# Will this change to a Trainium2 kernel pass its check?

The kernel runs 3 model parts in a row (w2v, aftf, olmo1) on the 8 cores of one Trainium2 chip. It is written with Tile and Bass and kept as a source tree under src/, which a build step joins into one file. The check builds it, runs it in the instruction-level simulator with the race detector on, and compares the outputs with a reference. The source before the change passes.

## The change

~~~diff
--- a/src/aftf/load.py
+++ b/src/aftf/load.py
@@ -1,24 +1,28 @@
 from src.aftf.config import BA, BK, BM, BQ, BUP, BV, GA, GM
+from src.common import vectors
+from src.common.section import section
 from src.common.stream import blocked, folded
-def vectors(K):
-    i, t, loads = K.ins, K.A["vec2_b"], []
-    for name, c, n in (("g_a", GA, 8), ("b_a", BA, 8), ("b_q", BQ, 1), ("b_k", BK, 1), ("b_v", BV, 1), ("g_m", GM, 8), ("b_m", BM, 8)):
-        loads.append((t, t[:, c : c + n], i["aftf_" + name][:].rearrange("(p k) -> p k", k=n)))
-    loads.append((t, t[:, BUP : BUP + 4], i["aftf_b_mup"][:].rearrange("(j p) -> p j", p=128), "by elements"))
-    loads.append((K.A["bkrow"], K.A["bkrow"][:, :], i["aftf_b_k"][:].unsqueeze(0)))
-    for n, src in (("bo2", "b_o"), ("bd2", "b_mdown")):
-        loads.append((K.A[n], K.A[n][:, :], i["aftf_" + src][:].unsqueeze(0).broadcast_to([64, 1024])))
-    return loads
-def cast(K):
-    K.nc.gpsimd.tensor_copy(K.A["vec2"][:, 0:39], K.A["vec2_b"][:, 0:39])
+ROW = {"g_a": 0, "b_a": 1024, "g_m": 2048, "b_m": 3072, "b_mup": 4096, "b_q": 4608, "b_k": 4736, "b_v": 4864}
+COLUMNS = ((GA, 0, 8, 8), (BA, 1024, 8, 8), (GM, 2048, 8, 8), (BM, 3072, 8, 8), (BUP, 4096, 1, 4), (BQ, 4608, 1, 1), (BK, 4736, 1, 1), (BV, 4864, 1, 1))
+def rows(K):
+    return [vectors.row(K, "rows2", "aftf_" + n, c) for n, c in ROW.items()]
+def columns(K):
+    nc, a = K.nc, K.A
+    with section(K, "vectors_aftf") as s:
+        ps, c = a.bank(5)[:, 0:39], ROW["b_k"]
+        s.dve.wait(s.pe.tick(vectors.flip(K, ps, a["rows2"], COLUMNS)))
+        nc.vector.tensor_copy(a["bkrow"][:, :], a["rows2"][:, c : c + 128])
+        s.dve.tick(nc.vector.tensor_copy(a["vec2"][:, 0:39], ps))
+        s.last(s.pe, a["rows2"], a["ones"])
+        s.last(s.dve, a["rows2"], a["bkrow"], a["vec2"], a.pair[2])
+def after(K):
+    return [(K.A[n], K.A[n][:, :], K.ins["aftf_" + src][:].unsqueeze(0).broadcast_to([64, 1024])) for n, src in (("bo2", "b_o"), ("bd2", "b_mdown"))]
 def positions(K):
     return [blocked(K, "pos", "aftf_pos")]
 def early(K):
-    return [
-        *(folded(K, f"w{n}2", "aftf_w_" + n) for n in "kvq"),
-        folded(K, "wup2", "aftf_w_mup"),
-        blocked(K, "wdn2", "aftf_w_mdown"),
-    ]
+    return [folded(K, f"w{n}2", "aftf_w_" + n) for n in "kvq"]
+def mlp(K):
+    return [folded(K, "wup2", "aftf_w_mup"), blocked(K, "wdn2", "aftf_w_mdown")]
 def late(K):
     return [blocked(K, "wo2", "aftf_w_o")]
 
--- a/src/aftf/plan.py
+++ b/src/aftf/plan.py
@@ -1,13 +1,13 @@
 from src.common.types import BF16, F32
 KB = 1024
 PLAN = {
-    "pos": (42 * KB, (128, 4, 512), BF16, 0, 9),
+    "pos": (42 * KB, (128, 4, 512), BF16, 6, 9),
     "nearT": (156 * KB + 256, (128, 1280), BF16, 0, 10),
-    "wq2": (22 * KB, (128, 8, 128), BF16, 5, 10),
-    "wk2": (24 * KB, (128, 8, 128), BF16, 5, 10),
-    "wv2": (20 * KB, (128, 8, 128), BF16, 5, 10),
-    "wup2": (26 * KB, (128, 8, 512), BF16, 5, 14),
-    "wdn2": (34 * KB, (128, 4, 1024), BF16, 5, 14),
+    "wq2": (22 * KB, (128, 8, 128), BF16, 8, 10),
+    "wk2": (24 * KB, (128, 8, 128), BF16, 8, 10),
+    "wv2": (20 * KB, (128, 8, 128), BF16, 8, 10),
+    "wup2": (26 * KB, (128, 8, 512), BF16, 8, 14),
+    "wdn2": (34 * KB, (128, 4, 1024), BF16, 8, 14),
     "wo2": (70 * KB, (128, 8, 1024), BF16, 8, 12),
     "x1_s": (123 * KB + 512, (128, 8, 64), BF16, 8, 10),
     "x1_d": (135 * KB, (128, 8, 512), BF16, 7, 10),
@@ -30,7 +30,7 @@
     "bo2": (199 * KB, (64, 1024), BF16, 5, 8),
     "bd2": (201 * KB, (64, 1024), BF16, 5, 15),
     "vec2": (197 * KB + 160, (128, 40), F32, 0, 15),
-    "vec2_b": (198 * KB, (128, 40), BF16, 0, 7),
+    "rows2": (32 * KB + 256, (1, 4992), BF16, 1, 7),
     "stg2": (197 * KB + 512, (128, 3, 16), F32, 4, 15),
     "negmax": (198 * KB + 512, (128, 8), F32, 0, 10),
     "bkrow": (198 * KB + 128, (1, 128), BF16, 0, 10),
--- a/src/common/mlp.py
+++ b/src/common/mlp.py
@@ -28,7 +28,7 @@
             s.last(s.act, hid, a[p.vec], a.pair[3])
             banks.give(s.act.tick(nc.scalar.activation(out=out, in_=ps, func=ACTF.Gelu_apprx_tanh, bias=b)))
             yield
-def down(K, s, p, banks, tiles):
+def down(K, s, p, banks, tiles, dve=True):
     nc, a, T = K.nc, K.A, p.T
     w, hid = a[p.wdn], a[p.hid]
     s.pe.wait(*banks.emptied[-1:])
@@ -37,18 +37,18 @@
             ps = banks.take(nr * T)
             for k in range(4):
                 mm = nc.tensor.matmul(ps, lhsT=w[:, k, 128 * j : 128 * j + 128], rhs=hid[:, k, r0 * T : r0 * T + nr * T], start=k == 0, stop=k == 3)
-            e, copy = ((s.dve, nc.vector.tensor_copy), (s.act, nc.scalar.copy))[banks.i % 2]
+            e, copy = (s.dve, nc.vector.tensor_copy) if dve and banks.i % 2 == 0 else (s.act, nc.scalar.copy)
             e.wait(s.pe.tick(mm))
             out = a[f"{p.ps}{j // 4}"]
             s.last(s.pe, w, hid)
             s.last(e, out, a.pair[3])
             banks.give(e.tick(copy(out[:, r0 : r0 + nr, T * (j % 4) : T * (j % 4) + T], ps.rearrange("p (s t) -> p s t", t=T))))
             yield
-def run(K, p, ups=(), downs=(), loads=()):
+def run(K, p, ups=(), downs=(), loads=(), dve=True):
     a = K.A
     with section(K, f"mlp_{p.hid}_{len(ups)}{len(downs)}") as s:
         banks = Banks(K, s)
-        for steps in (up(K, s, p, banks, ups), down(K, s, p, banks, downs)):
+        for steps in (up(K, s, p, banks, ups), down(K, s, p, banks, downs, dve)):
             for _ in steps:
                 if banks.i == 1:
                     K.stream.put(K, s, loads, (s.pe, 1))
--- a/src/common/warm.py
+++ b/src/common/warm.py
@@ -1,9 +1,11 @@
 from src.common.section import section
+def matmuls(K, ps, n):
+    ident = K.A["ident"]
+    for _ in range(n):
+        step = K.nc.tensor.matmul(ps, lhsT=ident[:, :], rhs=ident[:, :].unsqueeze(1).broadcast_to([128, 4, 128]), start=True, stop=True)
+    return step
 def run(K, n):
     with section(K, "warm") as s:
-        ident = K.A["ident"]
-        for _ in range(n):
-            step = K.nc.tensor.matmul(K.A.bank(7)[:, 0:128], lhsT=ident[:, :], rhs=ident[:, :], start=True, stop=True)
-        s.pe.tick(step)
-        s.last(s.pe, ident, K.A.pair[3])
+        s.pe.tick(matmuls(K, K.A.bank(7), n))
+        s.last(s.pe, K.A["ident"], K.A.pair[3])
 
--- a/src/schedule.py
+++ b/src/schedule.py
@@ -28,39 +28,39 @@
     load_(K, "first", load.first(K))
     load.entered(K)
     consts.make(K)
+    load_(K, "late_rows", load.late_rows(K))
     K.read_rank()
     load_(K, "kept", load.kept(K) + load.after(K))
     with exchange.round_of(K, 6, "h0_1", "mixA_d", "mixB_d", "hA_d", "pA_d0", "pA_d1"):
         w2v_enter.run(K)
         gather(K, "h0_1", "h0_s")
-        load.late_columns(K)
-        both = attend.Attend(K, (w2v.A, w2v.B))
-        attend.steps(K, both, 12, qkv.Rest(K, load.second(K)))
+        both, dense = attend.Attend(K, (w2v.A, w2v.B)), qkv.Dense(K)
+        attend.steps(K, both, 12, qkv.Rest(K, load.project(K)))
         scatter(K, "mixA_d", "mixA_s")
-        attend.steps(K, both, 5, kept=attend.FLIPS)
-        project.matmuls(K, A, olmo1_load.vectors(K) + olmo1_load.gate_up(K, "up00", "up01"))
+        attend.steps(K, both, 5, dense, kept=attend.FLIPS)
+        project.matmuls(K, A, load.up(K) + aftf_load.rows(K) + olmo1_load.vectors(K) + olmo1_load.gate_up(K, "up00"))
         project.statistics(K, A)
         project.norm(K, A)
         project.columns(K, A)
         gather(K, "hA_d", "hA_s")
         project.bias(K, A)
         olmo1_load.cast(K)
-        attend.steps(K, both, 7)
+        attend.steps(K, both, 7, dense)
         scatter(K, "mixB_d", "mixB_s")
         tables.load(K, ACTF.Gelu_apprx_tanh)
+        mlp.run(K, A, range(4), loads=load.down(K) + olmo1_load.gate_up(K, "up01", "gate00") + aftf_load.positions(K) + aftf_load.after(K))
         fold = olmo1_fold.Fold(K, 0)
         olmo1_fold.steps(K, fold, 8)
-        mlp.run(K, A, range(4), loads=load.third(K) + olmo1_load.gate_up(K, "gate00", "gate01") + aftf_load.positions(K) + aftf_load.early(K) + aftf_load.vectors(K))
-        mlp.run(K, A, downs=range(4))
+        mlp.run(K, A, downs=range(4), dve=False)
         scatter(K, "pA_d0", "pA_s0")
-        mlp.run(K, A, downs=range(4, 8))
+        mlp.run(K, A, downs=range(4, 8), dve=False)
         pA = scatter(K, "pA_d1", "pA_s1", later=True)
         project.matmuls(K, B)
         project.statistics(K, B)
+        aftf_load.columns(K)
         pA()
-        aftf_load.cast(K)
     with exchange.round_of(K, 5, "x1_d", "hB_d", "mix2_d", "h2_d0", "h2_d1"):
-        finish.run(K, A, ("stg2", 0), olmo1_load.gate_up(K, "up11"))
+        finish.run(K, A, ("stg2", 0), olmo1_load.gate_up(K, "gate01") + aftf_load.early(K))
         enter.run(K, a["yA"])
         project.columns(K, aftf_groups.ENTER)
         x1 = gather(K, "x1_d", "x1_s", later=True)
@@ -73,11 +73,11 @@
         near.flip(K)
         olmo1_fold.steps(K, fold, 4)
         warm.run(K, 20)
-        mix.run(K, aftf_load.late(K))
+        mix.run(K, aftf_load.late(K) + aftf_load.mlp(K))
         scatter(K, "mix2_d", "mix2_s")
         olmo1_fold.steps(K, fold)
         mlp.run(K, B, (0, 1))
-        project.matmuls(K, P, olmo1_load.gate_up(K, "up10", "gate10"))
+        project.matmuls(K, P, olmo1_load.gate_up(K, "up10", "up11", "gate10"))
         project.statistics(K, P)
         project.norm(K, P)
         mlp.run(K, B, (2,))
--- a/src/w2v/attend.py
+++ b/src/w2v/attend.py
@@ -26,9 +26,11 @@
         if 0 <= i - 4 < n:
             self.copied.append(copy(K, s, self.todo[i - 4], i - 4, *self.flipped[i - 4]))
         if rest:
-            rest.step(s, i)
+            rest.go(s, i, 0)
         if i < n:
             self.exps.append(weigh(K, s, self.todo[i], i, self.exps[-2:-1], [m for m, _ in self.flipped[i - 4 : i - 3]]))
+        if rest:
+            rest.go(s, i, 1)
         if 0 <= i - 3 < n:
             self.flipped.append(flip(K, s, i - 3, FLIPS[(i - 3) % 2], self.scaled[i - 3], self.copied[-2:-1]))
         if 0 <= i - 1 < n:
--- a/src/w2v/enter.py
+++ b/src/w2v/enter.py
@@ -1,42 +1,44 @@
-from src.common import norms, vectors
+from src.common import norms, vectors, warm
 from src.common.section import section
 from src.common.types import ACTF, ALU
 from src.w2v import qkv
 from src.w2v.config import D, EPS
-from src.w2v.load import BA, EARLY_COLUMNS, GA
+from src.w2v.load import BA, EARLY_COLUMNS, GA, LATE_COLUMNS
 ROWS, X = 80, 5
 GROUPS = ((0, 1), (2, 3), (4,))
 def run(K):
     nc, a, st = K.nc, K.A, K.A["st1"]
     with section(K, "enter_w2v") as s:
-        columns = s.pe.tick(vectors.flip(K, a.bank(7)[:, 0:18], a["rows0"], EARLY_COLUMNS))
+        early, late = a.bank(7)[:, 0:18], a.bank(7)[:, 32:53]
+        vectors.flip(K, early, a["rows0"], EARLY_COLUMNS)
+        columns = s.pe.tick(vectors.flip(K, late, a["rows1"], LATE_COLUMNS))
+        warm.matmuls(K, a.bank(6), 9)
         sums = [sums_of(K, s, t) for t in (3, 4)]
         for t in (0, 1):
             ready = norms.stats(s, nc, a[f"xt{t}"], st[:, t, :])
         for t in (0, 1):
             ready = norms.mean_var(s, nc, st[:, t, :], ready)
-        ready = {0: norms.rstd(s, nc, st[:, 0:2, :], EPS, a["power"][:, 0:2], ready)}
-        two = norms.mean_var(s, nc, st[:, 2, :], norms.stats(s, nc, a["xt2"], st[:, 2, :]))
-        norms.moments(s, nc, st[:, 3, :], D, sums[0])
-        ready[1] = norms.rstd(s, nc, st[:, 2:4, :], EPS, a["power"][:, 0:2], (s.dve, s.dve.n))
-        flipped = [flip(K, s, t, normalize(K, s, t, ready[0])) for t in (0, 1)]
+        first = norms.rstd(s, nc, st[:, 0:2, :], EPS, a["power"][:, 0:2], ready)
+        norms.mean_var(s, nc, st[:, 2, :], norms.stats(s, nc, a["xt2"], st[:, 2, :]))
+        flipped = [flip(K, s, t, normalize(K, s, t, first)) for t in (0, 1)]
         s.dve.wait(columns)
-        s.act.wait(s.dve.tick(nc.vector.tensor_copy(a["vec0"][:, :], a.bank(7)[:, 0:18])))
+        nc.vector.tensor_copy(a["vec1"][:, 0:21], late)
+        s.act.wait(s.dve.tick(nc.vector.tensor_copy(a["vec0"][:, :], early)))
         sc = st[0:ROWS, X, :]
         rows = norms.stats(s, nc, a["xe1"], sc)
         rows = norms.rstd(s, nc, sc, EPS, a["power"][0:ROWS, 0:1], norms.mean_var(s, nc, sc, rows))
         done = {0: emptied(K, s, 0, flipped[-1])}
-        ready[2] = norms.rstd(s, nc, st[:, 4:5, :], EPS, a["power"][:, 0:1], norms.moments(s, nc, st[:, 4, :], D, sums[1]))
-        keys, asked = keys_of(K, s, 0, done[0]), queries_of(K, s, 0)
-        taken = biased(K, s, 0, keys)
+        second = norms.rstd(s, nc, st[:, 2:4, :], EPS, a["power"][:, 0:2], norms.moments(s, nc, st[:, 3, :], D, sums[0]))
         s.dve.wait(rows)
         x = s.dve.tick(norms.normalize(nc, a["xe1"][:, :], a["xe1"][:, :], sc))
+        third = norms.rstd(s, nc, st[:, 4:5, :], EPS, a["power"][:, 0:1], norms.moments(s, nc, st[:, 4, :], D, sums[1]))
+        keys = keys_of(K, s, 0, done[0])
         sent = row_columns(K, s, x)
-        flipped = [flip(K, s, t, normalize(K, s, t, ready[1])) for t in (2, 3)]
+        taken, asked = biased(K, s, 0, keys), queries_of(K, s, 0)
+        flipped = [flip(K, s, t, normalize(K, s, t, second)) for t in (2, 3)]
         stored = [values_of(K, s, t, 6, sent[0]) for t in (0, 1)]
-        last = normalize(K, s, 4, ready[2])
+        last, asked = normalize(K, s, 4, third), asking(K, s, 0, asked)
         done[1] = emptied(K, s, 1, flipped[-1])
-        asked = asking(K, s, 0, asked)
         stored = qkv.valued(K, s, s.act, 0, 2, a.bank(6)[:, 0:256], stored[-1])
         flipped = flip(K, s, 4, last, *done[0])
         keys, more = keys_of(K, s, 1, [taken, *done[1]]), queries_of(K, s, 1, asked)
@@ -48,10 +50,11 @@
         biased(K, s, 2, keys)
         asking(K, s, 2, more)
         qkv.valued(K, s, s.dve, 4, 1, a.bank(6)[:, 0:128], values_of(K, s, 4, 6, stored))
-        s.last(s.pe, a["rows0"], a["ones"], a["ident"], a["xe1"], a["h0_0"], *(a[f"w{n}1"] for n in "qkv"), *(a[f"xt{t}"] for t in range(5)))
+        s.last(s.pe, a["rows0"], a["rows1"], a["ones"], a["ident"], a["xe1"], a["h0_0"], *(a[f"w{n}1"] for n in "qkv"), *(a[f"xt{t}"] for t in range(5)))
         s.last(s.pool, st, a["power"])
         for e in (s.act, s.dve):
             s.last(e, a["h0_0"], a["vec0"], st, *a.pair)
+        s.last(s.dve, a["vec1"])
         s.last(s.act, a["sq"], a["xt3"], a["xt4"])
 def sums_of(K, s, t):
     x, junk, sc = K.A[f"xt{t}"], K.A["sq"][:, 2 * (t % 2) : 2 * (t % 2) + 2, :], K.A["st1"][:, t, :]
--- a/src/w2v/load.py
+++ b/src/w2v/load.py
@@ -1,6 +1,5 @@
 from concourse import bass
 from src.common import vectors
-from src.common.section import section
 from src.common.stream import blocked, folded
 from src.w2v.config import A, B, rows
 GA, BA, BQ, BK = 0, 8, 16, 17
@@ -14,17 +13,14 @@
     t = [(xt[t], xt[t][:, :], x[128 * t : 128 * t + 128, :]) for t in range(5)]
     v = {n: vectors.row(K, "rows0", "w2v_" + n, c) for n, c in EARLY.items()}
     w = {n: folded(K, f"w{n}1", "w2v_w_" + n) for n in "kqv"}
-    return [*t[0:2], v["g_a"], v["b_a"], v["b_k"], v["b_q"], *t[2:4], w["k"], w["q"], w["v"], t[4]]
+    return [*t[0:4], v["g_a"], v["b_a"], v["b_k"], v["b_q"], t[4], w["k"], w["q"], w["v"]]
 def entered(K):
     nc, x, xe = K.nc, K.ins["w2v_x"], K.A["xe1"]
     rank = nc.scalar.partition_id()
     nc.scalar.dma_start(out=xe[0:64, :], in_=x[bass.ds(rank * 64 + 640, 64), :])
     nc.scalar.dma_start(out=xe[64:80, :], in_=x[bass.ds(rank * 16 + 1152, 16), :])
-    for n, c in LATE.items():
-        _, dst, src = vectors.row(K, "rows1", "w2v_" + n, c)
-        nc.scalar.dma_start(out=dst, in_=src)
-    _, dst, src = vectors.row(K, "bo1", "w2v_b_o", 0)
-    nc.scalar.dma_start(out=dst, in_=src)
+def late_rows(K):
+    return [vectors.row(K, "rows1", "w2v_" + n, c) for n, c in LATE.items()] + [vectors.row(K, "bo1", "w2v_b_o", 0)]
 def kept(K):
     out = []
     for g in (A, B):
@@ -34,15 +30,10 @@
     return out
 def after(K):
     return [(K.A["bd1"], K.A["bd1"][:, :], K.ins["w2v_b_down"][:].unsqueeze(0).broadcast_to([96, 1024]))]
-def second(K):
-    return [blocked(K, "wo1", "w2v_w_o"), folded(K, "wup1", "w2v_w_up")]
-def third(K):
+def project(K):
+    return [blocked(K, "wo1", "w2v_w_o")]
+def up(K):
+    return [folded(K, "wup1", "w2v_w_up")]
+def down(K):
     return [blocked(K, "wdn1", "w2v_w_down")]
-def late_columns(K):
-    with section(K, "vectors_w2v") as s:
-        ps = K.A.bank(7)[:, 0:21]
-        s.dve.wait(s.pe.tick(vectors.flip(K, ps, K.A["rows1"], LATE_COLUMNS)))
-        s.dve.tick(K.nc.vector.tensor_copy(K.A["vec1"][:, 0:21], ps))
-        s.last(s.pe, K.A["rows1"], K.A["ones"])
-        s.last(s.dve, K.A["vec1"], K.A.pair[3])
 
--- a/src/w2v/qkv.py
+++ b/src/w2v/qkv.py
@@ -1,3 +1,4 @@
+from src.common import warm
 from src.common.types import ACTF, ALU
 from src.w2v.config import BLOCK
 from src.w2v.load import BK, BQ
@@ -27,55 +28,78 @@
 def parity(cols, odd):
     return cols.rearrange("p (i two) -> p i two", two=2)[:, :, odd]
 class Rest:
-    STEPS = {3: "keys", 4: "more", 5: "values", 6: "queries_b0", 7: "more_values", 8: "flip_values", 9: "queries_b1"}
+    CHUNKS = {2: (1, 1), 3: (2, 1), 4: (1, 0), 5: (1, 1), 6: (1, 1), 7: (1, 1), 8: (1, 1), 9: (1, 1), 10: (1, 1)}
     def __init__(self, K, loads):
-        self.K, self.h0, self.h1, self.marks, self.loads = K, K.A["h0_0"], K.A["h0_1"], [], loads
-    def step(self, s, i):
-        s.pe.wait(*self.marks)
-        if i in self.STEPS:
-            self.s = s
-            self.marks.append(getattr(self, self.STEPS[i])(self.K.A.bank(7)))
+        self.K, self.h0, self.h1, self.marks, self.loads, self.ps = K, K.A["h0_0"], K.A["h0_1"], [], loads, K.A.bank(7)
+        self.pieces = self.all()
+    def go(self, s, i, place):
+        self.s = s
+        if not place:
+            s.pe.wait(*self.marks)
+        n = self.CHUNKS.get(i, (0, 0))[place]
+        for _ in range(n):
+            next(self.pieces)
+        if n:
             s.last(s.pe, self.h0, self.h1, *(self.K.A[f"w{n}1"] for n in "qkv"))
-            s.last(self.marks[-1][0], self.K.A.pair[3])
-    def project(self, ps, w, cols):
-        return self.s.pe.tick(features(self.K, ps, w, cols))
-    def keys(self, ps):
-        full = self.project(ps, "wk1", lambda k: self.h1[:, :, 80 * k : 80 * k + 64])
-        self.K.stream.put(self.K, self.s, self.loads, full)
-        return biased(self.K, self.s, BLOCK, 512, ps, full)
-    def more(self, ps):
-        K, s, kT, b = self.K, self.s, self.K.A["kT"], self.K.A["vec0"][:, BK : BK + 1]
-        self.project(ps[:, 0:128], "wk1", lambda k: self.h1[:, :, 80 * k + 64 : 80 * k + 80])
-        full = self.project(ps[:, 128:320], "wq1", lambda k: self.some(k, 1))
-        s.dve.wait(full)
+            s.last(s.act, self.K.A.pair[3])
+            s.last(s.dve, self.K.A.pair[3])
+    def project(self, ps, w, cols, by):
+        self.s.pe.wait(*self.marks)
+        for k in range(8):
+            step = self.K.nc.tensor.matmul(ps, lhsT=self.K.A[w][:, k, :], rhs=cols(k), start=k == 0, stop=k == 7)
+            if k < 7 and k % by == by - 1:
+                yield
+        self.full = self.s.pe.tick(step)
+    def all(self):
+        K, ps, h0, h1, kT, b = self.K, self.ps, self.h0, self.h1, self.K.A["kT"], self.K.A["vec0"][:, BK : BK + 1]
+        first, rest = (lambda k: h1[:, :, 80 * k : 80 * k + 64]), (lambda k: h1[:, :, 80 * k + 64 : 80 * k + 80])
+        yield from self.project(ps, "wk1", first, 2)
+        K.stream.put(K, self.s, self.loads, self.full)
+        self.marks.append(biased(K, self.s, BLOCK, 512, ps, self.full))
+        yield
+        yield from self.project(ps[:, 0:128], "wk1", rest, 8)
+        yield
+        yield from self.project(ps[:, 128:320], "wq1", lambda k: self.some(k, 1), 8)
+        s = self.s
+        s.dve.wait(self.full)
         s.last(s.dve, kT)
         s.dve.tick(K.nc.vector.tensor_scalar(out=kT[:, BLOCK + 512 : BLOCK + 640], in0=ps[:, 0:128], scalar1=b, scalar2=None, op0=ALU.add))
-        return queries(K, s, "A", 320, 192, ps[:, 128:320], full)
+        self.marks.append(queries(K, s, "A", 320, 192, ps[:, 128:320], self.full))
+        yield
+        yield from self.project(ps[:, 0:320], "wq1", lambda k: parity(h0[:, k, :], 0), 3)
+        self.marks.append(queries(K, self.s, "B", 0, 320, ps[:, 0:320], self.full))
+        yield
+        yield from self.project(ps, "wv1", first, 2)
+        self.transposed(ps, 0, 512)
+        yield
+        yield from self.project(ps[:, 0:128], "wv1", rest, 8)
+        self.transposed(ps[:, 0:128], 512, 128)
+        yield
+        s, vT = self.s, K.A["vT"]
+        s.pe.wait(*self.marks)
+        for t in range(5):
+            step = K.nc.tensor.transpose(K.A.half(7)[:, 128 * t : 128 * t + 128], vT[:, 128 * t : 128 * t + 128], K.A["ident"][:, :])
+        s.last(s.pe, vT, K.A["ident"])
+        s.last(s.act, vT)
+        self.marks.append(valued(K, s, s.act, 5, 5, K.A.half(7)[:, 0:640], s.pe.tick(step)))
+        yield
+        yield from self.project(ps[:, 0:192], "wq1", lambda k: self.some(k, 0), 8)
+        yield
+        yield from self.project(ps[:, 192:320], "wq1", lambda k: h1[:, 6:8, 80 * k : 80 * k + 64], 8)
+        yield
+        yield from self.project(ps[:, 320:448], "wq1", rest, 8)
+        self.marks.append(queries(K, self.s, "B", 320, 448, ps[:, 0:448], self.full))
+        yield
     def some(self, k, odd):
         return self.h1[:, 0:6, 80 * k : 80 * k + 64].rearrange("p r (i two) -> p r i two", two=2)[:, :, :, odd]
-    def values(self, ps):
-        return self.transposed(ps, 0, 512, self.project(ps, "wv1", lambda k: self.h1[:, :, 80 * k : 80 * k + 64]))
-    def more_values(self, ps):
-        ps = ps[:, 0:128]
-        self.vT = self.transposed(ps, 512, 128, self.project(ps, "wv1", lambda k: self.h1[:, :, 80 * k + 64 : 80 * k + 80]))
-        return self.vT
-    def transposed(self, ps, c, n, full):
-        self.s.act.wait(full)
-        return self.s.act.tick(self.K.nc.scalar.copy(self.K.A["vT"][:, c : c + n], ps))
-    def flip_values(self, _):
-        K, ps = self.K, self.K.A.half(7)[:, 0:640]
-        self.s.pe.wait(self.vT)
-        for t in range(5):
-            step = K.nc.tensor.transpose(ps[:, 128 * t : 128 * t + 128], K.A["vT"][:, 128 * t : 128 * t + 128], K.A["ident"][:, :])
-        self.s.last(self.s.pe, K.A["vT"], K.A["ident"])
-        self.s.last(self.s.act, K.A["vT"])
-        return valued(K, self.s, self.s.act, 5, 5, ps, self.s.pe.tick(step))
-    def queries_b0(self, ps):
-        full = self.project(ps[:, 0:320], "wq1", lambda k: parity(self.h0[:, k, :], 0))
-        return queries(self.K, self.s, "B", 0, 320, ps[:, 0:320], full)
-    def queries_b1(self, ps):
-        self.project(ps[:, 0:192], "wq1", lambda k: self.some(k, 0))
-        self.project(ps[:, 192:320], "wq1", lambda k: self.h1[:, 6:8, 80 * k : 80 * k + 64])
-        full = self.project(ps[:, 320:448], "wq1", lambda k: self.h1[:, :, 80 * k + 64 : 80 * k + 80])
-        return queries(self.K, self.s, "B", 320, 448, ps[:, 0:448], full)
+    def transposed(self, ps, c, n):
+        self.s.act.wait(self.full)
+        self.marks.append(self.s.act.tick(self.K.nc.scalar.copy(self.K.A["vT"][:, c : c + n], ps)))
+class Dense:
+    def __init__(self, K):
+        self.K = K
+    def go(self, s, i, place):
+        if place:
+            warm.matmuls(self.K, self.K.A.bank(7), 1)
+            s.last(s.pe, self.K.A["ident"], self.K.A.pair[3])
 
~~~

## Review

Which order do the sections have in src/schedule.py?

~~~text
$ cat -n src/schedule.py | sed -n '1,80p'
1	from src.aftf import enter, mix, near
2	from src.aftf import groups as aftf_groups
3	from src.aftf import load as aftf_load
4	from src.aftf import plan as aftf_plan
5	from src.common import arena, consts, exchange, finish, mlp, project, stores, tables, warm
6	from src.common.context import Kernel
7	from src.common.types import ACTF
8	from src.olmo1 import down, gateup
9	from src.olmo1 import enter as olmo1_enter
10	from src.olmo1 import fold as olmo1_fold
11	from src.olmo1 import load as olmo1_load
12	from src.olmo1 import plan as olmo1_plan
13	from src.w2v import attend, load, qkv
14	from src.w2v import enter as w2v_enter
15	from src.w2v import config as w2v
16	from src.w2v import plan as w2v_plan
17	from src.w2v.groups import GROUP
18	PLAN = {**consts.PLAN, **w2v_plan.PLAN, **aftf_plan.PLAN, **olmo1_plan.PLAN}
19	def run(tc, ins, outs):
20	    nc = tc.nc
21	    with nc.sbuf_tensor("arena", [128, arena.SIZE // 4], arena.F32) as slab:
22	        K = Kernel(tc, ins, outs, arena.Arena(nc, slab, PLAN))
23	        with tc.manual_schedule():
24	            stages(K)
25	def stages(K):
26	    a, load_ = K.A, K.stream.issue
27	    A, B, (C, D), P = GROUP["A"], GROUP["B"], aftf_groups.STRIPES, aftf_groups.PROJECT
28	    load_(K, "first", load.first(K))
29	    load.entered(K)
30	    consts.make(K)
31	    K.read_rank()
32	    load_(K, "kept", load.kept(K) + load.after(K))
33	    with exchange.round_of(K, 6, "h0_1", "mixA_d", "mixB_d", "hA_d", "pA_d0", "pA_d1"):
34	        w2v_enter.run(K)
35	        gather(K, "h0_1", "h0_s")
36	        load.late_columns(K)
37	        both = attend.Attend(K, (w2v.A, w2v.B))
38	        attend.steps(K, both, 12, qkv.Rest(K, load.second(K)))
39	        scatter(K, "mixA_d", "mixA_s")
40	        attend.steps(K, both, 5, kept=attend.FLIPS)
41	        project.matmuls(K, A, olmo1_load.vectors(K) + olmo1_load.gate_up(K, "up00", "up01"))
42	        project.statistics(K, A)
43	        project.norm(K, A)
44	        project.columns(K, A)
45	        gather(K, "hA_d", "hA_s")
46	        project.bias(K, A)
47	        olmo1_load.cast(K)
48	        attend.steps(K, both, 7)
49	        scatter(K, "mixB_d", "mixB_s")
50	        tables.load(K, ACTF.Gelu_apprx_tanh)
51	        fold = olmo1_fold.Fold(K, 0)
52	        olmo1_fold.steps(K, fold, 8)
53	        mlp.run(K, A, range(4), loads=load.third(K) + olmo1_load.gate_up(K, "gate00", "gate01") + aftf_load.positions(K) + aftf_load.early(K) + aftf_load.vectors(K))
54	        mlp.run(K, A, downs=range(4))
55	        scatter(K, "pA_d0", "pA_s0")
56	        mlp.run(K, A, downs=range(4, 8))
57	        pA = scatter(K, "pA_d1", "pA_s1", later=True)
58	        project.matmuls(K, B)
59	        project.statistics(K, B)
60	        pA()
61	        aftf_load.cast(K)
62	    with exchange.round_of(K, 5, "x1_d", "hB_d", "mix2_d", "h2_d0", "h2_d1"):
63	        finish.run(K, A, ("stg2", 0), olmo1_load.gate_up(K, "up11"))
64	        enter.run(K, a["yA"])
65	        project.columns(K, aftf_groups.ENTER)
66	        x1 = gather(K, "x1_d", "x1_s", later=True)
67	        project.norm(K, B)
68	        project.columns(K, B)
69	        x1()
70	        gather(K, "hB_d", "hB_s")
71	        project.bias(K, B)
72	        near.weigh(K)
73	        near.flip(K)
74	        olmo1_fold.steps(K, fold, 4)
75	        warm.run(K, 20)
76	        mix.run(K, aftf_load.late(K))
77	        scatter(K, "mix2_d", "mix2_s")
78	        olmo1_fold.steps(K, fold)
79	        mlp.run(K, B, (0, 1))
80	        project.matmuls(K, P, olmo1_load.gate_up(K, "up10", "gate10"))
~~~

What do tick, wait and last do in src/common/section.py, and how does a section close?

~~~text
$ cat -n src/common/section.py | sed -n '1,40p'
1	from contextlib import contextmanager
2	ENGINES = ("tensor", "scalar", "vector", "gpsimd")
3	def whole(t):
4	    return t[tuple(slice(None) for _ in t.shape)]
5	class Clock:
6	    def __init__(self, section, engine, sem):
7	        self.section, self.engine, self.sem, self.n, self.seen = section, engine, sem, 0, {}
8	    def tick(self, step):
9	        step.then_inc(self.sem, 1)
10	        self.n += 1
11	        return self, self.n
12	    def wait(self, *marks):
13	        for clock, n in marks:
14	            if clock.section is self.section and self.seen.get(clock, 0) < n:
15	                self.seen[clock] = n
16	                self.engine.wait_ge(clock.sem, n)
17	class Section:
18	    def __init__(self, nc, sems, done):
19	        self.done, self.at_end, self.loads = done, {}, {}
20	        self.sp = Clock(self, nc.sync, None)
21	        self.clocks = [Clock(self, getattr(nc, e), sem) for e, sem in zip(ENGINES, sems)]
22	        self.pe, self.act, self.dve, self.pool = self.clocks
23	    def free(self, mark, *tensors):
24	        self.done.setdefault((mark[0].sem, mark[1]), []).extend(map(whole, tensors))
25	    def last(self, clock, *tensors):
26	        for t in tensors:
27	            self.at_end[clock, t.name] = t
28	    def close(self):
29	        for (clock, _), t in self.at_end.items():
30	            self.free((clock, clock.n), t)
31	        for c in self.clocks:
32	            if c.n:
33	                self.done.setdefault((c.sem, c.n), [])
34	@contextmanager
35	def section(K, name):
36	    done = {}
37	    with K.nc.named_scope(name), K.tc.tile_critical(name=name, done=done):
38	        s = Section(K.nc, K.sems, done)
39	        yield s
40	        s.close()
~~~

Section order is in stages, from line 28 on (lines 28 to 80 printed); a section hands tiles over at the last tick of each clock (section.py lines 28 to 33), so a matmul after the last PE tick lies outside the mark. Where do the dense matmuls of attend stand against the PE ticks?

~~~text
$ cat -n src/w2v/attend.py | sed -n '1,80p'
1	from src.common.section import section
2	from src.common.types import ACTF, ALU, AX
3	from src.w2v.config import BLOCK
4	from src.w2v.load import BV
5	def units(g, b):
6	    q0, n = g.spans[b]
7	    return [(g, b, e, q0 + 128 * i, 128 * i) for i in range(n // 128) for e in range(2)] + [(g, b, None, q0 + n - 64, n - 64)]
8	def pieces(g, b):
9	    q, end = g.spans[b][0], sum(g.spans[b])
10	    while q < end:
11	        stop = min(end, (q // 256 + 1) * 256)
12	        yield q - g.spans[b][0], q // 256, q % 256 // 32, (stop - q) // 32
13	        q = stop
14	FLIPS = (4, 6)
15	class Attend:
16	    def __init__(self, K, groups):
17	        self.K, self.s, self.i = K, None, 0
18	        self.todo = [u for g in groups for b in range(2) for u in units(g, b)]
19	        self.exps, self.scaled, self.flipped, self.copied, self.mixed = [], [], [], [], []
20	    def into(self, s):
21	        self.s = s
22	    def ends(self, i):
23	        return 0 <= i < len(self.todo) and (i + 1 == len(self.todo) or self.todo[i + 1][:2] != self.todo[i][:2])
24	    def step(self, rest=None):
25	        K, s, i, n = self.K, self.s, self.i, len(self.todo)
26	        if 0 <= i - 4 < n:
27	            self.copied.append(copy(K, s, self.todo[i - 4], i - 4, *self.flipped[i - 4]))
28	        if rest:
29	            rest.step(s, i)
30	        if i < n:
31	            self.exps.append(weigh(K, s, self.todo[i], i, self.exps[-2:-1], [m for m, _ in self.flipped[i - 4 : i - 3]]))
32	        if 0 <= i - 3 < n:
33	            self.flipped.append(flip(K, s, i - 3, FLIPS[(i - 3) % 2], self.scaled[i - 3], self.copied[-2:-1]))
34	        if 0 <= i - 1 < n:
35	            self.scaled.append(scale(K, s, i - 1, self.exps[i - 1]))
36	        if self.ends(i - 4):
37	            self.mixed.append(mix(K, s, *self.todo[i - 4][:2], self.copied[-2:], self.mixed[-1:]))
38	        self.i += 1
39	def weigh(K, s, unit, i, pair_free, p_free):
40	    nc, a = K.nc, K.A
41	    g, b, e, q0, _ = unit
42	    q, kT, pair, p, att = a["q" + g.name], a["kT"], a.pair[i % 2], a[f"p{i % 4}"], a["att1"]
43	    st = att[:, i, :]
44	    s.pe.wait(*pair_free)
45	    for half in range(2):
46	        c = BLOCK * b + 320 * half
47	        for e1 in (0, 1) if e is None else (e,):
48	            rows = slice(64 * e1, 64 * e1 + 64)
49	            out, cols = (pair[rows, half, 0:320], slice(q0, q0 + 64)) if e is None else (pair[:, half, 0:320], slice(q0, q0 + 128))
50	            step = nc.tensor.matmul(out, lhsT=q[rows, cols], rhs=kT[rows, c : c + 320], start=True, stop=True)
51	    s.dve.wait(s.pe.tick(step))
52	    top = s.dve.tick(nc.vector.tensor_reduce(out=st[:, 0:1], in_=pair[:, :, 0:320], axis=AX.XY, op=ALU.max, negate=True))
53	    s.act.wait(top, *p_free)
54	    out = p[:, :].rearrange("p (h c) -> p h c", h=2)
55	    s.last(s.pe, q, kT)
56	    s.last(s.act, pair, att, p)
57	    return s.act.tick(nc.scalar.activation(out=out, in_=pair[:, :, 0:320], func=ACTF.Exp, bias=st[:, 0:1], scale=1.0, accum_out=st[:, 1:2]))
58	def scale(K, s, i, ready):
59	    nc, p, att = K.nc, K.A[f"p{i % 4}"], K.A["att1"]
60	    st = att[:, i, :]
61	    s.dve.wait(ready)
62	    s.dve.wait(s.dve.tick(nc.vector.reciprocal(st[:, 2:3], st[:, 1:2])))
63	    s.last(s.dve, p, att)
64	    return s.dve.tick(nc.vector.tensor_scalar(out=p[:, :], in0=p[:, :], scalar1=st[:, 2:3], scalar2=None, op0=ALU.mult))
65	def flip(K, s, i, bank, ready, bank_free):
66	    nc, p, ps = K.nc, K.A[f"p{i % 4}"], K.A.half(bank)
67	    s.pe.wait(ready, *bank_free)
68	    for r in range(5):
69	        step = nc.tensor.transpose(ps[:, 128 * r : 128 * r + 128], p[:, 128 * r : 128 * r + 128], K.A["ident"][:, :])
70	    s.last(s.pe, p, K.A["ident"], K.A.pair[bank // 2])
71	    return s.pe.tick(step), bank
72	def copy(K, s, unit, i, ready, bank):
73	    nc, a = K.nc, K.A
74	    _, b, e, _, c = unit
75	    cols = a.half(bank)[:, 0:640].rearrange("p (r t) -> p r t", r=5)
76	    clock, put = (s.dve, nc.vector.tensor_copy) if i % 4 == 3 else (s.act, nc.scalar.copy)
77	    clock.wait(ready)
78	    for e1 in (0, 1) if e is None else (e,):
79	        pT, n = a[f"pT{2 * b + e1}"], 64 if e is None else 128
80	        step = put(pT[:, :, c : c + n], cols[:, :, 64 * e1 : 64 * e1 + 64] if e is None else cols)
~~~

Where does src/common/arena.py place tiles, banks and pairs, and how are lifetimes of the plan used?

~~~text
$ cat -n src/common/arena.py | sed -n '1,29p'
1	from src.common.types import BF16, F32
2	SIZE = 207 * 1024
3	PAIRS = 4
4	ROOT = {"y0_root": [1280, 1024], "y1_root0": [256, 1024], "y1_root1": [256, 1024], "y2_root0": [256, 1536], "y2_root1": [256, 512]}
5	def width(shape, dtype):
6	    n = 4 if dtype == F32 else 2
7	    for d in shape[1:]:
8	        n *= d
9	    return n
10	def check(plan):
11	    rows = [(o, o + width(s, t), a, b, n) for n, (o, s, t, a, b) in plan.items()]
12	    for i, (lo, hi, a, b, n) in enumerate(rows):
13	        assert hi <= SIZE and lo % 32 == 0, f"{n} ends at {hi}"
14	        for lo2, hi2, a2, b2, n2 in rows[:i]:
15	            assert hi <= lo2 or hi2 <= lo or b < a2 or b2 < a, f"{n} and {n2} share bytes in stages {max(a, a2)}..{min(b, b2)}"
16	class Arena:
17	    def __init__(self, nc, slab, plan):
18	        check(plan)
19	        base = nc.lookup_mloc(slab).addr
20	        self.t = {n: nc.alloc_sbuf_tensor_at(n, list(s), t, offset=base + o) for n, (o, s, t, _, _) in plan.items()}
21	        for name, shape in ROOT.items():
22	            self.t[name] = nc.dram_tensor(name, shape, BF16)
23	        self.pair = [nc.alloc_psum_tensor(f"pair{i}", [128, 2, 512], F32) for i in range(PAIRS)]
24	    def __getitem__(self, name):
25	        return self.t[name]
26	    def bank(self, i):
27	        return self.pair[i // 2][:, i % 2, :]
28	    def half(self, i):
29	        return self.pair[i // 2][:, i % 2, :].bitcast(BF16)
~~~

Which offsets and lifetimes does src/w2v/plan.py give, as neighbours of rows2 at 32 KB + 256?

~~~text
$ cat -n src/w2v/plan.py | sed -n '1,56p'
1	from src.common.types import BF16, F32
2	KB = 1024
3	PLAN = {
4	    **{f"xt{t}": ((46 + 2 * t) * KB, (128, 1024), BF16, 0, 0) for t in range(5)},
5	    "xe1": (56 * KB, (80, 1024), BF16, 0, 0),
6	    "sq": (33 * KB, (128, 4, 1024), BF16, 0, 0),
7	    "h0_s": (58 * KB, (128, 8, 80), BF16, 0, 1),
8	    "h0_0": (0, (128, 8, 640), BF16, 0, 2),
9	    "h0_1": (10 * KB, (128, 8, 640), BF16, 0, 2),
10	    "wq1": (121 * KB, (128, 8, 128), BF16, 0, 2),
11	    "wk1": (123 * KB, (128, 8, 128), BF16, 0, 2),
12	    "wv1": (125 * KB, (128, 8, 128), BF16, 0, 2),
13	    "vT": (190 * KB, (128, 640), BF16, 1, 2),
14	    "qA": (135 * KB, (128, 512), BF16, 0, 6),
15	    "qB": (136 * KB, (128, 768), BF16, 0, 6),
16	    "kT": (137 * KB + 512, (128, 1280), BF16, 0, 6),
17	    "v": (140 * KB, (128, 10, 128), BF16, 0, 6),
18	    "p0": (142 * KB + 512, (128, 640), BF16, 2, 6),
19	    "p1": (142 * KB + 1792, (128, 640), BF16, 2, 6),
20	    "p2": (142 * KB + 3072, (128, 640), BF16, 2, 6),
21	    "p3": (142 * KB + 4352, (128, 640), BF16, 2, 6),
22	    **{f"pT{i}": ((181 * KB, 147 * KB + 512)[i // 2] + 4480 * (i % 2), (128, 5, 448), BF16, 2, 6) for i in range(4)},
23	    "wo1": (70 * KB, (128, 8, 1024), BF16, 0, 7),
24	    "wup1": (86 * KB, (128, 8, 512), BF16, 0, 9),
25	    "wdn1": (94 * KB, (128, 4, 1024), BF16, 0, 11),
26	    "xA": (102 * KB, (64, 1024), F32, 0, 8),
27	    "xB": (106 * KB, (96, 1024), F32, 0, 13),
28	    "xAb": (110 * KB, (64, 1024), BF16, 0, 5),
29	    "xBb": (112 * KB, (96, 1024), BF16, 0, 7),
30	    "mixA_s": (114 * KB, (128, 8, 64), BF16, 2, 4),
31	    "mixA_d": (115 * KB, (128, 8, 64), BF16, 0, 4),
32	    "mixB_s": (116 * KB, (128, 8, 96), BF16, 3, 7),
33	    "mixB_d": (117 * KB + 512, (128, 8, 96), BF16, 0, 7),
34	    "hA_s": (121 * KB, (128, 8, 64), BF16, 4, 6),
35	    "hB_s": (122 * KB, (128, 8, 96), BF16, 7, 9),
36	    "hA_d": (127 * KB, (128, 8, 512), BF16, 0, 6),
37	    "hB_d": (143 * KB, (128, 8, 768), BF16, 7, 9),
38	    "hidA": (159 * KB, (128, 4, 512), BF16, 6, 6),
39	    "hidB": (159 * KB, (128, 4, 768), BF16, 9, 11),
40	    **{f"pA_s{h}": (165 * KB + 4096 * h, (128, 8, 256), BF16, 6, 8) for h in range(2)},
41	    **{f"pA_d{h}": (173 * KB + 4096 * h, (128, 8, 256), BF16, 0, 8) for h in range(2)},
42	    **{f"pB_s{h}": (181 * KB + 6144 * h, (128, 8, 384), BF16, 11, 13) for h in range(2)},
43	    **{f"pB_d{h}": (143 * KB + 6144 * h, (128, 8, 384), BF16, 11, 13) for h in range(2)},
44	    "yA": (193 * KB, (64, 1024), BF16, 8, 10),
45	    "yB": (195 * KB, (96, 1024), BF16, 13, 14),
46	    "rows0": (22 * KB, (1, 2304), BF16, 0, 0),
47	    "rows1": (27 * KB, (1, 2688), BF16, 0, 1),
48	    "vec0": (198 * KB + 576, (128, 18), F32, 0, 2),
49	    "vec1": (197 * KB, (128, 40), F32, 0, 13),
50	    "bo1": (66 * KB, (1, 1024), BF16, 0, 7),
51	    "bd1": (68 * KB, (96, 1024), BF16, 0, 13),
52	    "st1": (62 * KB + 512, (128, 6, 16), F32, 0, 1),
53	    "stg1": (197 * KB + 768, (128, 2, 16), F32, 4, 13),
54	    "att1": (63 * KB, (128, 20, 4), F32, 2, 6),
55	    "zg": (64 * KB, (96, 1024), BF16, 4, 7),
56	}
~~~

The plans place rows1 at 27 KB up to 33024, rows2 at 33024 up to 43008, where pos starts at 42 KB = 43008, so rows2 touches neither; sq, wup2 and wdn2 do share its bytes in other stages. What else do the steps of attend do at the end of each step, and how does steps() build its section?

~~~text
$ cat -n src/w2v/attend.py | sed -n '80,103p'
80	        step = put(pT[:, :, c : c + n], cols[:, :, 64 * e1 : 64 * e1 + 64] if e is None else cols)
81	        s.last(clock, pT, a.pair[bank // 2])
82	    return clock.tick(step)
83	def mix(K, s, g, b, ready, bank_free):
84	    nc, a, n = K.nc, K.A, g.spans[b][1]
85	    out, mixed = a.bank(5)[:, 0:n], a[f"mix{g.name}_s"]
86	    s.pe.wait(*ready, *bank_free)
87	    for r in range(5):
88	        for e in range(2):
89	            rows, pT = slice(64 * e, 64 * e + 64), a[f"pT{2 * b + e}"]
90	            step = nc.tensor.matmul(out[rows, :], lhsT=a["v"][:, 5 * b + r, rows], rhs=pT[:, r, 0:n], start=r == 0, stop=r == 4)
91	            s.last(s.pe, pT, a["v"])
92	    s.dve.wait(s.pe.tick(step))
93	    for c, h, s0, ns in pieces(g, b):
94	        dst, src = mixed[:, s0 : s0 + ns, 32 * h : 32 * h + 32], out[:, c : c + 32 * ns].rearrange("p (s i) -> p s i", i=32)
95	        step = nc.vector.tensor_scalar(out=dst, in0=src, scalar1=a["vec1"][:, BV : BV + 1], scalar2=None, op0=ALU.add)
96	    s.last(s.dve, mixed, a["vec1"], a.pair[2])
97	    return s.dve.tick(step)
98	def steps(K, attend, n, rest=None, kept=FLIPS[:1]):
99	    with section(K, f"attend{attend.i}") as s:
100	        attend.into(s)
101	        for _ in range(n):
102	            attend.step(rest)
103	    assert len(attend.copied) == len(attend.flipped) or attend.flipped[-1][1] in kept, "the transposes of a paused unit would be lost"
~~~

In attend.py a flip tick or, at i=23, the mix tick follows the dense matmuls of each step, so they lie before a PE tick. The hazards to check are bank 7, the Rest marks, the dve marks in enter, PSUM kept in flip bank 6, and weights read before they are loaded. What do lines 1 to 80 of src/w2v/enter.py show about the order of ticks, waits and banks 6 and 7?

~~~text
$ cat -n src/w2v/enter.py | sed -n '1,80p'
1	from src.common import norms, vectors
2	from src.common.section import section
3	from src.common.types import ACTF, ALU
4	from src.w2v import qkv
5	from src.w2v.config import D, EPS
6	from src.w2v.load import BA, EARLY_COLUMNS, GA
7	ROWS, X = 80, 5
8	GROUPS = ((0, 1), (2, 3), (4,))
9	def run(K):
10	    nc, a, st = K.nc, K.A, K.A["st1"]
11	    with section(K, "enter_w2v") as s:
12	        columns = s.pe.tick(vectors.flip(K, a.bank(7)[:, 0:18], a["rows0"], EARLY_COLUMNS))
13	        sums = [sums_of(K, s, t) for t in (3, 4)]
14	        for t in (0, 1):
15	            ready = norms.stats(s, nc, a[f"xt{t}"], st[:, t, :])
16	        for t in (0, 1):
17	            ready = norms.mean_var(s, nc, st[:, t, :], ready)
18	        ready = {0: norms.rstd(s, nc, st[:, 0:2, :], EPS, a["power"][:, 0:2], ready)}
19	        two = norms.mean_var(s, nc, st[:, 2, :], norms.stats(s, nc, a["xt2"], st[:, 2, :]))
20	        norms.moments(s, nc, st[:, 3, :], D, sums[0])
21	        ready[1] = norms.rstd(s, nc, st[:, 2:4, :], EPS, a["power"][:, 0:2], (s.dve, s.dve.n))
22	        flipped = [flip(K, s, t, normalize(K, s, t, ready[0])) for t in (0, 1)]
23	        s.dve.wait(columns)
24	        s.act.wait(s.dve.tick(nc.vector.tensor_copy(a["vec0"][:, :], a.bank(7)[:, 0:18])))
25	        sc = st[0:ROWS, X, :]
26	        rows = norms.stats(s, nc, a["xe1"], sc)
27	        rows = norms.rstd(s, nc, sc, EPS, a["power"][0:ROWS, 0:1], norms.mean_var(s, nc, sc, rows))
28	        done = {0: emptied(K, s, 0, flipped[-1])}
29	        ready[2] = norms.rstd(s, nc, st[:, 4:5, :], EPS, a["power"][:, 0:1], norms.moments(s, nc, st[:, 4, :], D, sums[1]))
30	        keys, asked = keys_of(K, s, 0, done[0]), queries_of(K, s, 0)
31	        taken = biased(K, s, 0, keys)
32	        s.dve.wait(rows)
33	        x = s.dve.tick(norms.normalize(nc, a["xe1"][:, :], a["xe1"][:, :], sc))
34	        sent = row_columns(K, s, x)
35	        flipped = [flip(K, s, t, normalize(K, s, t, ready[1])) for t in (2, 3)]
36	        stored = [values_of(K, s, t, 6, sent[0]) for t in (0, 1)]
37	        last = normalize(K, s, 4, ready[2])
38	        done[1] = emptied(K, s, 1, flipped[-1])
39	        asked = asking(K, s, 0, asked)
40	        stored = qkv.valued(K, s, s.act, 0, 2, a.bank(6)[:, 0:256], stored[-1])
41	        flipped = flip(K, s, 4, last, *done[0])
42	        keys, more = keys_of(K, s, 1, [taken, *done[1]]), queries_of(K, s, 1, asked)
43	        done[2] = emptied(K, s, 2, flipped)
44	        taken, asked = biased(K, s, 1, keys), asking(K, s, 1, more)
45	        more = [values_of(K, s, t, 7, sent[1]) for t in (2, 3)]
46	        qkv.valued(K, s, s.act, 2, 2, a.bank(7)[:, 0:256], more[-1])
47	        keys, more = keys_of(K, s, 2, [taken, *done[2]]), queries_of(K, s, 2, asked)
48	        biased(K, s, 2, keys)
49	        asking(K, s, 2, more)
50	        qkv.valued(K, s, s.dve, 4, 1, a.bank(6)[:, 0:128], values_of(K, s, 4, 6, stored))
51	        s.last(s.pe, a["rows0"], a["ones"], a["ident"], a["xe1"], a["h0_0"], *(a[f"w{n}1"] for n in "qkv"), *(a[f"xt{t}"] for t in range(5)))
52	        s.last(s.pool, st, a["power"])
53	        for e in (s.act, s.dve):
54	            s.last(e, a["h0_0"], a["vec0"], st, *a.pair)
55	        s.last(s.act, a["sq"], a["xt3"], a["xt4"])
56	def sums_of(K, s, t):
57	    x, junk, sc = K.A[f"xt{t}"], K.A["sq"][:, 2 * (t % 2) : 2 * (t % 2) + 2, :], K.A["st1"][:, t, :]
58	    K.nc.scalar.activation(out=junk[:, 0, :], in_=x[:, :], func=ACTF.Identity, accum_out=sc[:, 2:3])
59	    return s.act.tick(K.nc.scalar.activation(out=junk[:, 1, :], in_=x[:, :], func=ACTF.Square, accum_out=sc[:, 3:4]))
60	def normalize(K, s, t, ready):
61	    x = K.A[f"xt{t}"][:, :]
62	    s.dve.wait(ready)
63	    return s.dve.tick(norms.normalize(K.nc, x, x, K.A["st1"][:, t, :]))
64	def chunk(K, t, k, n=128):
65	    c = 256 * (k % 4) + 128 * (t % 2)
66	    return K.A.half(2 * (t // 2 % 2) + k // 4)[:, c : c + n]
67	def flip(K, s, t, ready, *free):
68	    x = K.A[f"xt{t}"][:, :].rearrange("p (f k) -> p f k", k=8)
69	    s.pe.wait(ready, *free)
70	    for k in range(8):
71	        step = K.nc.tensor.transpose(chunk(K, t, k), x[:, :, k], K.A["ident"][:, :])
72	    return s.pe.tick(step)
73	def emptied(K, s, g, full):
74	    c, n = 256 * g, 128 * len(GROUPS[g])
75	    return [[empty(K, s, clock, K.A["h0_0"][:, k, c : c + n], chunk(K, 2 * g, k, n), k, full) for k in ks][-1] for clock, ks in halves(s)]
76	def halves(s):
77	    return (s.dve, range(4)), (s.act, range(4, 8))
78	def empty(K, s, clock, out, in_, k, full):
79	    nc, vec = K.nc, K.A["vec0"]
80	    g, b = vec[:, GA + k : GA + k + 1], vec[:, BA + k : BA + k + 1]
~~~

What do the remaining functions of src/w2v/enter.py wait on?

~~~text
$ cat -n src/w2v/enter.py | sed -n '81,116p'
81	    clock.wait(full)
82	    if clock is s.act:
83	        return s.act.tick(nc.scalar.activation(out=out, in_=in_, func=ACTF.Identity, bias=b, scale=g))
84	    return s.dve.tick(nc.vector.tensor_scalar(out=out, in0=in_, scalar1=g, scalar2=b, op0=ALU.mult, op1=ALU.add))
85	def row_columns(K, s, ready):
86	    nc, a = K.nc, K.A
87	    x, marks = a["xe1"][:, :].rearrange("p (f k) -> p f k", k=8), []
88	    s.pe.wait(ready)
89	    for half, (clock, ks) in enumerate(halves(s)):
90	        ps = a.half(6 + half)
91	        for k in ks:
92	            step = nc.tensor.transpose(ps[:, ROWS * (k % 4) : ROWS * (k % 4) + ROWS], x[:, :, k], a["ident"][0:ROWS, 0:ROWS])
93	        full = s.pe.tick(step)
94	        for k in ks:
95	            mark = empty(K, s, clock, a["h0_s"][:, k, :], ps[:, ROWS * (k % 4) : ROWS * (k % 4) + ROWS], k, full)
96	        s.free(mark, a["h0_s"])
97	        marks.append(mark)
98	    return marks
99	def keys_of(K, s, g, ready):
100	    c, n = 256 * g, 128 * len(GROUPS[g])
101	    s.pe.wait(*ready)
102	    return s.pe.tick(qkv.features(K, K.A.bank(4)[:, 0:n], "wk1", lambda k: K.A["h0_0"][:, k, c : c + n]))
103	def biased(K, s, g, full):
104	    n = 128 * len(GROUPS[g])
105	    return qkv.biased(K, s, 256 * g, n, K.A.bank(4)[:, 0:n], full)
106	def queries_of(K, s, g, *free):
107	    c, n = 256 * g, 128 * len(GROUPS[g])
108	    s.pe.wait(*free)
109	    return s.pe.tick(qkv.features(K, K.A.bank(5)[:, 0 : n // 2], "wq1", lambda k: qkv.parity(K.A["h0_0"][:, k, c : c + n], 1)))
110	def asking(K, s, g, full):
111	    n = 64 * len(GROUPS[g])
112	    return qkv.queries(K, s, "A", 128 * g, n, K.A.bank(5)[:, 0:n], full)
113	def values_of(K, s, t, bank, *free):
114	    s.pe.wait(*free)
115	    ps = K.A.bank(bank)[:, 128 * (t % 2) : 128 * (t % 2) + 128]
116	    return s.pe.tick(qkv.values(K, ps, lambda k: K.A["h0_0"][:, k, 128 * t : 128 * t + 128]))
~~~

On which engines do queries, valued and biased run, so that the marks of Rest cover the readers of bank 7?

~~~text
$ cat -n src/w2v/qkv.py | sed -n '1,80p'
1	from src.common.types import ACTF, ALU
2	from src.w2v.config import BLOCK
3	from src.w2v.load import BK, BQ
4	def features(K, ps, w, cols):
5	    for k in range(8):
6	        step = K.nc.tensor.matmul(ps, lhsT=K.A[w][:, k, :], rhs=cols(k), start=k == 0, stop=k == 7)
7	    return step
8	def values(K, ps, cols):
9	    for k in range(8):
10	        step = K.nc.tensor.matmul(ps, lhsT=cols(k), rhs=K.A["wv1"][:, k, :], start=k == 0, stop=k == 7)
11	    return step
12	def biased(K, s, c, n, ps, full):
13	    s.act.wait(full)
14	    s.last(s.act, K.A["kT"], K.A["vec0"])
15	    bias = K.A["vec0"][:, BK : BK + 1]
16	    return s.act.tick(K.nc.scalar.activation(out=K.A["kT"][:, c : c + n], in_=ps, func=ACTF.Identity, bias=bias))
17	def queries(K, s, g, c, n, ps, full):
18	    q, b = K.A["q" + g], K.A["vec0"][:, BQ : BQ + 1]
19	    s.dve.wait(full)
20	    s.last(s.dve, q, K.A["vec0"])
21	    return s.dve.tick(K.nc.vector.tensor_scalar(out=q[:, c : c + n], in0=ps, scalar1=b, scalar2=0.125, op0=ALU.add, op1=ALU.mult))
22	def valued(K, s, clock, t, n, ps, full):
23	    clock.wait(full)
24	    s.last(clock, K.A["v"])
25	    copy = K.nc.scalar.copy if clock is s.act else K.nc.vector.tensor_copy
26	    return clock.tick(copy(K.A["v"][:, t : t + n, :], ps.rearrange("p (t f) -> p t f", f=128)))
27	def parity(cols, odd):
28	    return cols.rearrange("p (i two) -> p i two", two=2)[:, :, odd]
29	class Rest:
30	    STEPS = {3: "keys", 4: "more", 5: "values", 6: "queries_b0", 7: "more_values", 8: "flip_values", 9: "queries_b1"}
31	    def __init__(self, K, loads):
32	        self.K, self.h0, self.h1, self.marks, self.loads = K, K.A["h0_0"], K.A["h0_1"], [], loads
33	    def step(self, s, i):
34	        s.pe.wait(*self.marks)
35	        if i in self.STEPS:
36	            self.s = s
37	            self.marks.append(getattr(self, self.STEPS[i])(self.K.A.bank(7)))
38	            s.last(s.pe, self.h0, self.h1, *(self.K.A[f"w{n}1"] for n in "qkv"))
39	            s.last(self.marks[-1][0], self.K.A.pair[3])
40	    def project(self, ps, w, cols):
41	        return self.s.pe.tick(features(self.K, ps, w, cols))
42	    def keys(self, ps):
43	        full = self.project(ps, "wk1", lambda k: self.h1[:, :, 80 * k : 80 * k + 64])
44	        self.K.stream.put(self.K, self.s, self.loads, full)
45	        return biased(self.K, self.s, BLOCK, 512, ps, full)
46	    def more(self, ps):
47	        K, s, kT, b = self.K, self.s, self.K.A["kT"], self.K.A["vec0"][:, BK : BK + 1]
48	        self.project(ps[:, 0:128], "wk1", lambda k: self.h1[:, :, 80 * k + 64 : 80 * k + 80])
49	        full = self.project(ps[:, 128:320], "wq1", lambda k: self.some(k, 1))
50	        s.dve.wait(full)
51	        s.last(s.dve, kT)
52	        s.dve.tick(K.nc.vector.tensor_scalar(out=kT[:, BLOCK + 512 : BLOCK + 640], in0=ps[:, 0:128], scalar1=b, scalar2=None, op0=ALU.add))
53	        return queries(K, s, "A", 320, 192, ps[:, 128:320], full)
54	    def some(self, k, odd):
55	        return self.h1[:, 0:6, 80 * k : 80 * k + 64].rearrange("p r (i two) -> p r i two", two=2)[:, :, :, odd]
56	    def values(self, ps):
57	        return self.transposed(ps, 0, 512, self.project(ps, "wv1", lambda k: self.h1[:, :, 80 * k : 80 * k + 64]))
58	    def more_values(self, ps):
59	        ps = ps[:, 0:128]
60	        self.vT = self.transposed(ps, 512, 128, self.project(ps, "wv1", lambda k: self.h1[:, :, 80 * k + 64 : 80 * k + 80]))
61	        return self.vT
62	    def transposed(self, ps, c, n, full):
63	        self.s.act.wait(full)
64	        return self.s.act.tick(self.K.nc.scalar.copy(self.K.A["vT"][:, c : c + n], ps))
65	    def flip_values(self, _):
66	        K, ps = self.K, self.K.A.half(7)[:, 0:640]
67	        self.s.pe.wait(self.vT)
68	        for t in range(5):
69	            step = K.nc.tensor.transpose(ps[:, 128 * t : 128 * t + 128], K.A["vT"][:, 128 * t : 128 * t + 128], K.A["ident"][:, :])
70	        self.s.last(self.s.pe, K.A["vT"], K.A["ident"])
71	        self.s.last(self.s.act, K.A["vT"])
72	        return valued(K, self.s, self.s.act, 5, 5, ps, self.s.pe.tick(step))
73	    def queries_b0(self, ps):
74	        full = self.project(ps[:, 0:320], "wq1", lambda k: parity(self.h0[:, k, :], 0))
75	        return queries(self.K, self.s, "B", 0, 320, ps[:, 0:320], full)
76	    def queries_b1(self, ps):
77	        self.project(ps[:, 0:192], "wq1", lambda k: self.some(k, 0))
78	        self.project(ps[:, 192:320], "wq1", lambda k: self.h1[:, 6:8, 80 * k : 80 * k + 64])
79	        full = self.project(ps[:, 320:448], "wq1", lambda k: self.h1[:, :, 80 * k + 64 : 80 * k + 80])
80	        return queries(self.K, self.s, "B", 320, 448, ps[:, 0:448], full)
~~~

What does fold keep over sections, now that mlp.run stands before the eight steps?

~~~text
$ cat -n src/olmo1/fold.py | sed -n '1,37p'
1	from src.common.section import section
2	from src.common.types import ALU
3	class Fold:
4	    def __init__(self, K, c):
5	        self.K, self.c, self.i, self.scaled, self.added = K, c, 0, [], []
6	        self.todo = [(w, k) for w in ("up", "gate") for k in range(8)]
7	    def into(self, s):
8	        self.s = s
9	    def step(self):
10	        if self.i < len(self.todo):
11	            self.scaled.append(self.scale(*self.todo[self.i]))
12	        if 0 < self.i <= len(self.todo):
13	            self.add(*self.todo[self.i - 1])
14	        self.i += 1
15	    def scale(self, w, k):
16	        s, a, nc = self.s, self.K.A, self.K.nc
17	        high, g, t = a[f"{w}{self.c}1"], a["vec3"], a[f"ft{self.c}{self.i % 3}"]
18	        s.last(s.dve, high, g, t)
19	        s.dve.wait(*self.added[-2:-1])
20	        return s.dve.tick(nc.vector.tensor_scalar(out=t[:, :], in0=high[:, k, :], scalar1=g[:, 8 + k : 9 + k], scalar2=None, op0=ALU.mult))
21	    def add(self, w, k):
22	        s, a, nc = self.s, self.K.A, self.K.nc
23	        low, g, t = a[f"{w}{self.c}0"], a["vec3"], a[f"ft{self.c}{(self.i - 1) % 3}"]
24	        s.dve.wait(self.scaled[self.i - 1])
25	        s.last(s.dve, low, g, t)
26	        w_, gain = low[:, k, :], g[:, k : k + 1]
27	        step = nc.vector.scalar_tensor_tensor(out=w_, in0=w_, scalar=gain, in1=t[:, :], op0=ALU.mult, op1=ALU.add)
28	        self.added.append(s.dve.tick(step))
29	def steps(K, fold, n=None):
30	    left = len(fold.todo) + 1 - fold.i
31	    n = left if n is None else min(n, left)
32	    if not n:
33	        return
34	    with section(K, f"fold{fold.c}{fold.i}") as s:
35	        fold.into(s)
36	        for _ in range(n):
37	            fold.step()
~~~

How do Banks, take and give in src/common/mlp.py guard the banks when DVE no longer copies?

~~~text
$ cat -n src/common/mlp.py | sed -n '1,54p'
1	from src.common.section import section
2	from src.common.types import ACTF
3	def chunks(T):
4	    n = 8 if 8 * T <= 512 else 4
5	    return [(r, n) for r in range(0, 8, n)]
6	class Banks:
7	    def __init__(self, K, s):
8	        self.K, self.s, self.i, self.emptied = K, s, 0, []
9	    def take(self, n):
10	        self.s.pe.wait(*self.emptied[-2:-1] if self.i > 1 else ())
11	        self.i += 1
12	        return self.K.A.bank(6 + (self.i - 1) % 2)[:, 0:n]
13	    def give(self, mark):
14	        self.emptied.append(mark)
15	        return mark
16	def up(K, s, p, banks, tiles):
17	    nc, a, T = K.nc, K.A, p.T
18	    h, w, hid = a[p.hd], a[p.wup], a[p.hid]
19	    for j in tiles:
20	        for r0, nr in chunks(T):
21	            ps = banks.take(nr * T)
22	            for k in range(8):
23	                cols = h[:, r0 : r0 + nr, T * k : T * k + T]
24	                mm = nc.tensor.matmul(ps, lhsT=w[:, k, 128 * j : 128 * j + 128], rhs=cols, start=k == 0, stop=k == 7)
25	            s.act.wait(s.pe.tick(mm))
26	            b, out = a[p.vec][:, p.bup + j : p.bup + j + 1], hid[:, j, r0 * T : r0 * T + nr * T]
27	            s.last(s.pe, h, w)
28	            s.last(s.act, hid, a[p.vec], a.pair[3])
29	            banks.give(s.act.tick(nc.scalar.activation(out=out, in_=ps, func=ACTF.Gelu_apprx_tanh, bias=b)))
30	            yield
31	def down(K, s, p, banks, tiles):
32	    nc, a, T = K.nc, K.A, p.T
33	    w, hid = a[p.wdn], a[p.hid]
34	    s.pe.wait(*banks.emptied[-1:])
35	    for j in tiles:
36	        for r0, nr in chunks(T):
37	            ps = banks.take(nr * T)
38	            for k in range(4):
39	                mm = nc.tensor.matmul(ps, lhsT=w[:, k, 128 * j : 128 * j + 128], rhs=hid[:, k, r0 * T : r0 * T + nr * T], start=k == 0, stop=k == 3)
40	            e, copy = ((s.dve, nc.vector.tensor_copy), (s.act, nc.scalar.copy))[banks.i % 2]
41	            e.wait(s.pe.tick(mm))
42	            out = a[f"{p.ps}{j // 4}"]
43	            s.last(s.pe, w, hid)
44	            s.last(e, out, a.pair[3])
45	            banks.give(e.tick(copy(out[:, r0 : r0 + nr, T * (j % 4) : T * (j % 4) + T], ps.rearrange("p (s t) -> p s t", t=T))))
46	            yield
47	def run(K, p, ups=(), downs=(), loads=()):
48	    a = K.A
49	    with section(K, f"mlp_{p.hid}_{len(ups)}{len(downs)}") as s:
50	        banks = Banks(K, s)
51	        for steps in (up(K, s, p, banks, ups), down(K, s, p, banks, downs)):
52	            for _ in steps:
53	                if banks.i == 1:
54	                    K.stream.put(K, s, loads, (s.pe, 1))
~~~

Which engines and marks do the norms helpers use, so that the new second rstd covers the mean_var of tile 2?

~~~text
$ cat -n src/common/norms.py | sed -n '1,19p'
1	from src.common.types import ALU
2	def stats(s, nc, x, sc):
3	    nc.vector.bn_stats(out=sc[:, 2:8], in_=x[:, 0:512])
4	    return s.dve.tick(nc.vector.bn_stats(out=sc[:, 8:14], in_=x[:, 512:1024]))
5	def mean_var(s, nc, sc, *ready):
6	    s.dve.wait(*ready)
7	    return s.dve.tick(nc.vector.bn_aggr(out=sc[:, 0:2], in_=sc[:, 2:14].rearrange("p (a b) -> p a b", a=2)))
8	def moments(s, nc, sc, n, *ready):
9	    s.dve.wait(*ready)
10	    s.dve.wait(s.dve.tick(nc.vector.tensor_scalar(out=sc[:, 0:1], in0=sc[:, 2:3], scalar1=1.0 / n, scalar2=None, op0=ALU.mult)))
11	    s.dve.wait(s.dve.tick(nc.vector.tensor_tensor(out=sc[:, 4:5], in0=sc[:, 0:1], in1=sc[:, 0:1], op=ALU.mult)))
12	    return s.dve.tick(nc.vector.scalar_tensor_tensor(out=sc[:, 1:2], in0=sc[:, 3:4], scalar=1.0 / n, in1=sc[:, 4:5], op0=ALU.mult, op1=ALU.subtract))
13	def rstd(s, nc, sc, eps, power, ready):
14	    v = sc[:, :, 1] if len(sc.shape) == 3 else sc[:, 1:2]
15	    s.pool.wait(ready)
16	    s.pool.wait(s.pool.tick(nc.gpsimd.tensor_scalar(out=v, in0=v, scalar1=float(eps), scalar2=None, op0=ALU.add)))
17	    return s.pool.tick(nc.gpsimd.tensor_tensor(out=v, in0=v, in1=power, op=ALU.pow))
18	def normalize(nc, z, x, sc):
19	    return nc.vector.tensor_scalar(out=z, in0=x, scalar1=sc[:, 0:1], scalar2=sc[:, 1:2], op0=ALU.subtract, op1=ALU.mult)
~~~

norms, fold and mlp close several hazards: the rstd of tiles 2 and 3 waits on a later DVE mark than mean_var, fold reads gate01 first at its index 8, which is in the four steps after finish.run. The open bank 7 accumulation stays unconfirmed.

## Verdict

1. rows2 spans 33024 to 43008, between rows1 and pos. It shares bytes with sq, wup2 and wdn2 in other stages.
2. Rest: CHUNKS gives 18 turns and all() has 18 pieces. project waits on all marks before bank 7 is rewritten. The kT copy on DVE precedes the queries tick (qkv.py 50 to 53). Keys are ready before i=5, flipped values at i=9 before the mix at i=11.
3. Dense writes bank 7 without a tick. A flip tick follows through i=22 and the mix tick at i=23; flips use banks 4 and 6.
4. Enter: the moments mark of tile 3 is later on DVE than mean_var of tile 2. The PE waits on x, behind both vector copies, before the transposes reuse bank 7; warm matmuls precede them in bank 6.
5. Fold reads up01 and up00 in its first eight steps, after both loads. gate01 is first read at index 8, after finish.run.
6. down with ACT alone keeps the emptied marks.
7. In-section waits name earlier marks, so they form no cycle.
8. Open: an accumulation paused across other banks, and the three-dimensional broadcast operand of warm. Weighed as likely harmless, since the paused bank gets no other matmul.

Forecast: passes.

## The check

~~~text
tile_stack_w2v_aftf_olmo1.py: 39 modules, 1404 lines
Relative error of output 0 in the simulator: 3.680e-03
Relative error of output 1 in the simulator: 4.888e-03
Relative error of output 2 in the simulator: 5.939e-03
1 passed
~~~

## What the pass rests on

The changed kernel passed with relative errors up to 5.939e-03. Bank 7 is reused inside one attend step, after the wait in Rest.go at place 0. Does the race detector report bank 7 when the wait at the head of Rest.project is taken away?

The wait on all marks in Rest.project orders a new projection into bank 7 behind the last reader of that bank. The wait in Rest.go comes once a step, at place 0, but at i=3 the biased activation on ACT is issued at place 0 and the wk1 projection into columns 0 to 128 follows at place 1. In the weigh between them the PE waits for an older exp mark alone. Without the wait the PE should overwrite bank 7 while ACT still reads it: a data race.

~~~diff
--- a/src/w2v/qkv.py
+++ b/src/w2v/qkv.py
@@ -44,7 +44,6 @@
             s.last(s.act, self.K.A.pair[3])
             s.last(s.dve, self.K.A.pair[3])
     def project(self, ps, w, cols, by):
-        self.s.pe.wait(*self.marks)
         for k in range(8):
             step = self.K.nc.tensor.matmul(ps, lhsT=self.K.A[w][:, k, :], rhs=cols(k), start=k == 0, stop=k == 7)
             if k < 7 and k % by == by - 1:
~~~

A PSUM bank conflict is likely: the race detector should name a PE matmul write in pair3 (bank 7) against the ACT activation of biased that reads the same bank in section attend0.

~~~text
tile_stack_w2v_aftf_olmo1.py: 39 modules, 1403 lines
E   concourse.bass_interp.WorkerRaceCondition: Worker process crashed during simulation: 1 (exit code 1), 2 (exit code 1), 3 (exit code 1), 4 (exit code 1), 5 (exit code 1), 6 (exit code 1), 7 (exit code 1), 8 (exit code 1)
E   Worker 1 raised bass_rust.PsumBankConflict: PSUM bank conflict (core 0): Activation READ(pair3) and the earlier PE WRITE(pair3) both use PSUM bank 7, partitions 0-31, and nothing orders them: the earlier instruction is PE instruction #205 and engine Activation is only synchronized with PE instructions through #198. Two engines may not access one 2048-byte PSUM bank within the same 32-partition quadrant at the same time, reads included and whether or not their bytes overlap (here partitions 0-127 on PE and 0-127 on Activation): the bank is one single-ported RAM per partition and the hardware does not arbitrate. On trn2 the NEFF runs to completion and NRT reports TRAINIUM_NC_ERROR_TYPE_PSUM_COLLISION (NRT_EXEC_COMPLETED_WITH_ERR, code 1004), a colliding read can return corrupted data and a colliding Activation or DVE write is mostly dropped; measured for every pairing of a PE write, an Activation read or write and a DVE read or write in one block, clean across quadrants and across banks. Order the two with a semaphore wait, or put them on different banks. (neuron-cc's scheduler fen
E   Prior Instruction I-713 :  PE Matmult out=[dt.float32@pair3_set+512:[[1024, 128], [1, 128]]] in=[dt.bfloat16@timed_kernel/h0_1_108_set+384:[[5120, 128], [640, 8], [1, 16]], dt.bfloat16@timed_kernel/wk1_110_set+512:[[1024, 128], [1, 128]]] start_tensor_calc=False stop_tensor_calc=False tile_size=(128, 128) tile_position=(0, 0)  layer=timed_kernel/attend0
E   Current Instruction I-701 : ACT Activation wait:S[steps_tensor]>=23 out=[dt.bfloat16@timed_kernel/kT_115_set+640:[[1280, 128], [1, 512]]] in=[dt.float32@pair3_set+512:[[1024, 128], [1, 512]], dt.float32@timed_kernel/vec0_154_set+17:[[18, 128], [1, 1]], 1, 0] func=ActivationFunctionType.Identity  update:S[steps_scalar]++1 layer=timed_kernel/attend0
E   Prior WRITE AP: PhysicalAccessPattern(ap=[[1024, 128], [1, 128]], offset=512, dtype=dt.float32, dynamic_ap_info=None, memref='pair3', memsetref='pair3_set', shape_register=None, bass_ap=None)
E   Current READ AP: PhysicalAccessPattern(ap=[[1024, 128], [1, 512]], offset=512, dtype=dt.float32, dynamic_ap_info=None, memref='pair3', memsetref='pair3_set', shape_register=None, bass_ap=None)
E   Prior Instruction Traceback:
E     File "test_sim_stack_w2v_aftf_olmo1.py", line 1161, in test_tile_stack_w2v_aftf_olmo1
E       _rtest()
E     File "test_sim_stack_w2v_aftf_olmo1.py", line 867, in test_tile_stack_w2v_aftf_olmo1
E       _ret = tile_stack_w2v_aftf_olmo1_kernel(tc, ins, outs)
E     File "src/main.py:6, in tile_stack_w2v_aftf_olmo1_kernel
E       schedule__run(tc, ins, outs)
E     File "src/schedule.py:24, in schedule__run
E       schedule__stages(K)
E     File "src/schedule.py:38, in schedule__stages
E       w2v_attend__steps(K, both, 12, w2v_qkv__Rest(K, w2v_load__project(K)))
E     File "src/w2v/attend.py:104, in w2v_attend__steps
E       attend.step(rest)
E     File "src/w2v/attend.py:33, in step
E       rest.go(s, i, 1)
E     File "src/w2v/qkv.py:41, in go
E       next(self.pieces)
E     File "src/w2v/qkv.py:59, in all
E       yield from self.project(ps[:, 0:128], "wk1", rest, 8)
E     File "src/w2v/qkv.py:48, in project
E       step = self.K.nc.tensor.matmul(ps, lhsT=self.K.A[w][:, k, :], rhs=cols(k), start=k == 0, stop=k == 7)
E   Current Instruction Traceback:
E     File "test_sim_stack_w2v_aftf_olmo1.py", line 1161, in test_tile_stack_w2v_aftf_olmo1
E       _rtest()
E     File "test_sim_stack_w2v_aftf_olmo1.py", line 867, in test_tile_stack_w2v_aftf_olmo1
E       _ret = tile_stack_w2v_aftf_olmo1_kernel(tc, ins, outs)
E     File "src/main.py:6, in tile_stack_w2v_aftf_olmo1_kernel
E       schedule__run(tc, ins, outs)
E     File "src/schedule.py:24, in schedule__run
E       schedule__stages(K)
E     File "src/schedule.py:38, in schedule__stages
E       w2v_attend__steps(K, both, 12, w2v_qkv__Rest(K, w2v_load__project(K)))
E     File "src/w2v/attend.py:104, in w2v_attend__steps
E       attend.step(rest)
...
E       self.marks.append(w2v_qkv__biased(K, self.s, w2v_config__BLOCK, 512, ps, self.full))
E     File "src/w2v/qkv.py:17, in w2v_qkv__biased
E       return s.act.tick(K.nc.scalar.activation(out=K.A["kT"][:, c : c + n], in_=ps, func=common_types__ACTF.Identity, bias=bias))
E   (The other workers' errors are in this exception's `raised`, and on stderr.)
1 failed
~~~

## Why

In src/w2v/qkv.py the change lets Rest issue pieces at two places in an attend step, while Rest.go waits on the marks only at place 0. At i=3 the biased activation on ACT, issued at place 0, reads bank 7 of pair3, and at place 1 the PE projects wk1 into columns 0 to 128 of that bank. The PE wait on self.marks in Rest.project orders the two. The run without it failed in attend0 on these two accesses, with PsumBankConflict under WorkerRaceCondition. The runs do not isolate the other parts of the change, such as rows2, Dense or the moved loads.

Bank 7 projections in Rest held where the PE had waited for the bank's earlier readers, and failed where one followed an ACT read without that wait.

Read before the verdict: src/schedule.py:1-80, src/common/section.py:1-40, src/w2v/attend.py:1-80, src/common/arena.py:1-29, src/w2v/plan.py:1-56, src/w2v/attend.py:80-103, src/w2v/enter.py:1-80, src/w2v/enter.py:81-116, src/w2v/qkv.py:1-80, src/olmo1/fold.py:1-37, src/common/mlp.py:1-54, src/common/norms.py:1-19.
